# Will this change to a Trainium2 kernel pass its check?

The kernel runs 3 model parts in a row (glmedge, zamba, falcon3) on the 8 cores of one Trainium2 chip. It is written with Tile and Bass and kept as a source tree under src/, which a build step joins into one file. The check builds it, runs it in the instruction-level simulator with the race detector on, and compares the outputs with a reference. The source before the change passes.

## The change

~~~diff
--- a/src/glmedge/order.py
+++ b/src/glmedge/order.py
@@ -7,7 +7,9 @@
     for b in range(2):
         prep.transpose(k, b, 4)
         prep.statistics(k, b)
+    clock.keep(k, 14, 3)
     qkv.project(k, 0, qkv.K)
+    clock.keep(k, 12, 3)
     prep.transpose(k, 2)
     prep.statistics(k, 2)
     qkv.project(k, 0, qkv.V)
@@ -44,14 +46,14 @@
     attention.transpose(k, 1)
     clock.keep(k, 8, 5)
     attention.mix(k, 1)
+    oproj.project(k, 0)
+    oproj.residual(k, 0)
     attention.scores(k, 2)
+    oproj.hand_over(k, 0)
     attention.exponents(k, 2)
     attention.divide(k, 2)
-    clock.keep(k, 16, 5)
-    oproj.project(k, 0)
-    oproj.residual(k, 0)
+    clock.keep(k, 24, 4)
     attention.transpose(k, 2)
-    oproj.hand_over(k, 0)
     attention.mix(k, 2)
     oproj.project(k, 1)
     oproj.residual(k, 1)
~~~

## Review

The diff moves oproj.project(k, 0), oproj.residual(k, 0) and oproj.hand_over(k, 0) ahead in src/glmedge/order.py, drops one clock.keep and adds or alters others. What is the whole issue order in that file around both hunks?

~~~text
$ cat -n src/glmedge/order.py | sed -n '1,80p'
1	from src.common import clock, norm, vectors
2	from src.glmedge import attention, down, ffn, oproj, prep, qkv
3	from src.zamba import prep as zprep
4	FRONT, REAR = (0, 1), (2, 3)
5	def emit(k):
6	    clock.keep(k, 42, 3)
7	    for b in range(2):
8	        prep.transpose(k, b, 4)
9	        prep.statistics(k, b)
10	    qkv.project(k, 0, qkv.K)
11	    prep.transpose(k, 2)
12	    prep.statistics(k, 2)
13	    qkv.project(k, 0, qkv.V)
14	    qkv.project(k, 1, qkv.K)
15	    prep.double(k)
16	    prep.turn_tables(k)
17	    norm.spread(k, 0, 5, 6, 3)
18	    prep.scale_tables(k)
19	    vectors.own(k)
20	    qkv.project(k, 0, qkv.Q0)
21	    qkv.project(k, 0, qkv.Q1)
22	    qkv.values(k, 0)
23	    qkv.project(k, 1, qkv.V)
24	    qkv.rotate(k, 0)
25	    qkv.project(k, 1, qkv.Q0)
26	    attention.scores(k, 0)
27	    attention.exponents(k, 0)
28	    attention.divide(k, 0)
29	    qkv.project(k, 1, qkv.Q1)
30	    qkv.project(k, 2, qkv.K)
31	    attention.transpose(k, 0)
32	    qkv.values(k, 1)
33	    qkv.project(k, 2, qkv.V)
34	    attention.mix(k, 0)
35	    qkv.rotate(k, 1)
36	    qkv.project(k, 2, qkv.Q0)
37	    prep.own(k)
38	    attention.scores(k, 1)
39	    qkv.project(k, 2, qkv.Q1)
40	    attention.exponents(k, 1)
41	    qkv.values(k, 2)
42	    attention.divide(k, 1)
43	    qkv.rotate(k, 2)
44	    attention.transpose(k, 1)
45	    clock.keep(k, 8, 5)
46	    attention.mix(k, 1)
47	    attention.scores(k, 2)
48	    attention.exponents(k, 2)
49	    attention.divide(k, 2)
50	    clock.keep(k, 16, 5)
51	    oproj.project(k, 0)
52	    oproj.residual(k, 0)
53	    attention.transpose(k, 2)
54	    oproj.hand_over(k, 0)
55	    attention.mix(k, 2)
56	    oproj.project(k, 1)
57	    oproj.residual(k, 1)
58	    oproj.hand_over(k, 1)
59	    ffn.statistics(k, 0)
60	    for half in range(2):
61	        ffn.project(k, 0, half, (0,))
62	    oproj.project(k, 2)
63	    oproj.residual(k, 2)
64	    ffn.project(k, 0, 0, (1,))
65	    oproj.hand_over(k, 2)
66	    oproj.tell(k)
67	    ffn.project(k, 0, 1, (1,))
68	    ffn.spread(k, 0)
69	    ffn.activate(k, 0)
70	    feed(k, 1)
71	    feed(k, 2)
72	    for span in ((0,), (1,)):
73	        for half in range(2):
74	            ffn.project(k, 3, half, span)
75	    ffn.activate(k, 3)
76	    feed(k, 4)
77	    down.project(k, 0, FRONT + REAR)
78	    feed(k, 5)
79	    zprep.emit(k)
80	    down.project(k, 1, FRONT + REAR)
~~~

The order file showed attention.mix(k, 1) at line 46, then scores, exponents and divide of index 2, and oproj at lines 51, 52 and 54. From the moved oproj calls: which tiles, banks, engines and semaphores do oproj.project, residual and hand_over use in src/glmedge/oproj.py?

~~~text
$ cat -n src/glmedge/oproj.py | sed -n '1,70p'
1	from src.common import exchange, matmul, norm, stream, vectors
2	from src.common.types import AF, OP
3	from src.glmedge import plan
4	def bank(k, b):
5	    return k.bank[3 - b % 2]
6	def _squares(k, b):
7	    return k.t.sq[:, b % 2]
8	def project(k, b):
9	    s, w = k.s, stream.view(k, plan.WO, 16, 256)
10	    if b == 0:
11	        k.pe.wait_ge(s.full[plan.WO], 32)
12	    k.pe.wait_ge(s.v_act, (2, 3, 3)[b])
13	    if b == 2:
14	        k.pe.wait_ge(s.oproj_dve, 3)
15	    k.pe.wait_ge(s.recv[exchange.MIX][b], 16)
16	    heads = exchange.place(k, exchange.MIX, b)
17	    for m in range(2):
18	        pairs = [(w[:, c, m * 128:(m + 1) * 128], heads[:, c // 2, c % 2 * 128:c % 2 * 128 + 128]) for c in range(16)]
19	        last = matmul.run(k, bank(k, b)[:, m * 128:(m + 1) * 128], pairs)
20	    last.then_inc(s.oproj_pe, 1)
21	def residual(k, b):
22	    t, s, cols, ps = k.t, k.s, slice(b * 128, (b + 1) * 128), bank(k, b)
23	    k.dve.wait_ge(s.own_pool, 2)
24	    k.dve.wait_ge(s.oproj_pe, b + 1)
25	    k.dve.tensor_tensor(out=t.x1[:, :, cols], in0=ps[:, 0:256].rearrange("p (m t) -> p m t", m=2), in1=t.xT[:, :, cols], op=OP.add).then_inc(s.oproj_dve, 1)
26	    for m in range(2):
27	        k.dve.scalar_tensor_tensor(out=t.m_x1[:, b, m * 128:(m + 1) * 128], in0=ps[:, m * 128:(m + 1) * 128], scalar=t.vec[:, vectors.GM + m:vectors.GM + m + 1],
28	                                   in1=t.xTg[:, m, cols], op0=OP.mult, op1=OP.add).then_inc(s.oproj_dve, 1)
29	    k.act.wait_ge(s.oproj_dve, 3 * b + 1)
30	    if b == 2:
31	        k.act.wait_ge(s.ss_pe, 1)
32	    k.act.activation(_squares(k, b), t.x1[:, :, cols], AF.Square).then_inc(s.oproj_act, 1)
33	def hand_over(k, b):
34	    s, ps = k.s, k.bank[5][:, 480 + b:481 + b]
35	    if b == 0:
36	        k.pe.wait_ge(s.own_act, 3)
37	    k.pe.wait_ge(s.oproj_act, b + 1)
38	    norm.partial(k, _squares(k, b), ps)
39	    norm.attach(k, b + 1, ps, k.t.m_x1[:, b, 256:])
40	    k.pool.wait_ge(s.ss_dve, b + 1)
41	    exchange.send(k, exchange.X1, b, k.t.m_x1[:, b, :], s.sent)
42	def tell(k):
43	    k.pool.wait_ge(k.s.oproj_pe, 3)
44	    exchange.tell(k, 0, exchange.MIX)
~~~

oproj.py showed project 0 writing k.bank[3] (line 5) behind s.v_act >= 2 and recv MIX, residual reading that bank, hand_over writing k.bank[5] columns 480 on. From the attention calls around them in order.py: which banks, waits and engines do attention.scores, exponents, divide, transpose and mix use?

~~~text
$ cat -n src/glmedge/attention.py | sed -n '1,80p'
1	from src.common import consts, exchange, softmax
2	from src.common.types import BF16
3	from src.glmedge import config
4	def scores(k, b):
5	    t, s, n = k.t, k.s, (b + 1) * 128
6	    if b == 0:
7	        k.pe.wait_ge(s.const_pool, consts.MASKS)
8	        k.pe.wait_ge(s.prep_dve, 12)
9	    k.pe.wait_ge(s.qkv_dve, 3 * b + 3)
10	    for h in range(2):
11	        ps, u = k.bank[6 + h], 2 * b + h
12	        if b > 0:
13	            k.pe.wait_ge(s.att_act, u - 1)
14	        k.pe.matmul(ps[:, :n], t.rot[:, 1 + h, b * 128:(b + 1) * 128], t.rot[:, 0, :n], start=True, stop=False)
15	        k.pe.matmul(ps[:, n - 128:n], t.ident[:], t.mask[:], start=False, stop=True).then_inc(s.att_pe, 1)
16	def exponents(k, b):
17	    t, s, n, two = k.t, k.s, (b + 1) * 128, slice(2 * b, 2 * b + 2)
18	    k.dve.wait_ge(s.att_pe, 2 * b + 2)
19	    softmax.shift(k, k.psum[:, 6:8, 0:n], [t.stat[:, i, two] for i in range(4)], config.SCALE, s.att_max, 2 * b)
20	    k.act.wait_ge(s.att_max, 2 * b + 2)
21	    for u in (2 * b, 2 * b + 1):
22	        softmax.exponent(k, t.p[:, u, :n], k.bank[6 + u % 2][:, :n], t.stat[:, 1, u:u + 1], t.stat[:, 2, u:u + 1], config.SCALE).then_inc(s.att_act, 1)
23	def divide(k, b):
24	    t, s, n, two = k.t, k.s, (b + 1) * 128, slice(2 * b, 2 * b + 2)
25	    k.dve.wait_ge(s.att_act, 2 * b + 2)
26	    rows = [(t.p[:, u, :n], t.stat[:, 3, u:u + 1]) for u in (2 * b, 2 * b + 1)]
27	    softmax.divide(k, rows, [t.stat[:, i, two] for i in range(4)], s.att_dve, 3 * b)
28	def transpose(k, b):
29	    t, s, half = k.t, k.s, k.bank[0][:].bitcast(BF16)
30	    k.pe.wait_ge(s.prep_dve, 12)
31	    k.pe.wait_ge(s.att_pt, b)
32	    for h in range(2):
33	        k.pe.wait_ge(s.att_dve, 3 * b + h + 2)
34	        for r in range(b + 1):
35	            last = k.pe.transpose(half[:, h * 384 + r * 128:h * 384 + (r + 1) * 128], t.p[:, 2 * b + h, r * 128:(r + 1) * 128], t.ident[:])
36	    last.then_inc(s.att_tp, 1)
37	    k.act.wait_ge(s.att_tp, b + 1)
38	    k.act.copy(t.pT[:, :, 0:b + 1, b * 128:(b + 1) * 128], half[:, 0:768].rearrange("p (h r t) -> p h r t", h=2, r=3)[:, :, 0:b + 1, :]).then_inc(s.att_pt, 1)
39	def mix(k, b):
40	    t, s, ps = k.t, k.s, k.bank[1]
41	    k.pe.wait_ge(s.v_act, b + 1)
42	    k.pe.wait_ge(s.att_mix, b)
43	    k.pe.wait_ge(s.att_pt, b + 1)
44	    for h in range(2):
45	        for r in range(b + 1):
46	            last = k.pe.matmul(ps[:, h * 128:(h + 1) * 128], t.v[:, r, :], t.pT[:, h, r, b * 128:(b + 1) * 128], start=r == 0, stop=r == b)
47	    last.then_inc(s.att_pv, 1)
48	    k.act.wait_ge(s.att_pv, b + 1)
49	    k.act.copy(t.m_mix[:, b, :], ps[:, 0:256]).then_inc(s.att_mix, 1)
50	    k.pool.wait_ge(s.att_mix, b + 1)
51	    if b == 0:
52	        k.pool.wait_ge(s.entered, 16)
53	    exchange.send(k, exchange.MIX, b, t.m_mix[:, b, :], s.sent)
~~~

The look at oproj.py left open who else touches the banks it writes and the counts it waits on. From k.bank, s.v_act, own_act, own_pool and clock.keep there and in the diff: which lines of src set, bump or use them?

~~~text
$ grep -rnE 'k\.bank\[|v_act|own_act|own_pool|def keep|bank\(k' src
src/common/clock.py:1:def keep(k, n, bank):
src/common/clock.py:4:        k.pe.wait_ge(k.s.own_act, 3)
src/common/clock.py:6:        k.pe.matmul(k.bank[bank][:, 0:128], k.t.ones[:], k.t.ones[:], start=True, stop=True)
src/common/norm.py:20:    t, s, ps = k.t, k.s, k.bank[bank][:, first:first + 128 * count]
src/common/partial.py:7:        ps, before = k.bank[banks[i % len(banks)]], i - len(banks)
src/common/sems.py:5:    prep_pe prep_dve tab_dve tab_pe tab_act own_act own_pool stat_act norm_act norm_pe bc_act
src/common/sems.py:6:    qkv_pe qkv_act qkv_dve perm_pe v_act
src/common/sems.py:9:    ffn_pe ffn_dve ffn_act down_pe down_dve down_act add_pe x2_dve x2_act
src/common/sems.py:11:    cv_pe cv_act cv_dve lk_pe lk_act vd_pe vd_dve z_pe zs_dve z_dve z_act
src/zamba/link.py:6:    places = [k.bank[6][:, 0:384], k.bank[7][:, 0:256], k.bank[7][:, 256:384]]
src/zamba/link.py:13:    t, s, half = k.t, k.s, k.bank[(0, 1, 4)[r]].bitcast(BF16)
src/zamba/project.py:15:            k.pe.wait_ge(s.down_act, 6)
src/zamba/project.py:21:        matmul.run(k, k.bank[b % 2][:, j * 128:(j + 1) * 128], [(_weights(k, plan.V, c, slice(j * 128, j * 128 + 128)), _x(k, c, b)) for c in range(16)])
src/zamba/project.py:24:        matmul.run(k, k.bank[2 + b % 2][:, 0:128], [(w[:, c, :], _x(k, c, b)) for c in range(16)]).then_inc(s.zp_pe, 1)
src/zamba/project.py:39:    k.dve.tensor_tensor(out=t.u[:, 0:4, cols], in0=k.bank[b % 2][:].rearrange("p (j t) -> p j t", j=4), in1=t.bc[:, b, :].unsqueeze(1).to_broadcast([128, 4, 128]), op=OP.mult).then_inc(s.zu_dve, 1)
src/zamba/project.py:40:    k.dve.tensor_tensor(out=t.u[:, 4, cols], in0=k.bank[2 + b % 2][:, 0:128], in1=t.bc[:, b, :], op=OP.mult).then_inc(s.zu_dve, 1)
src/zamba/project.py:53:        last = matmul.run(k, k.bank[7][:, j * 128:(j + 1) * 128], [(_weights(k, plan.Z, c, slice(j * 128, j * 128 + 128)), _x(k, c, b)) for c in range(16)])
src/zamba/project.py:62:    k.dve.tensor_tensor(out=t.zs[:, b % 2, :].rearrange("p (j t) -> p j t", j=4), in0=k.bank[7].rearrange("p (j t) -> p j t", j=4),
src/zamba/dt.py:8:        k.pe.wait_ge(s.own_act, 3)
src/zamba/dt.py:11:    matmul.run(k, k.bank[4][:, 8 * b:8 * b + 8], pairs).then_inc(s.dt_pe, 1)
src/zamba/dt.py:17:        k.dve.scalar_tensor_tensor(out=t.dx[:, b, :], in0=k.bank[4][:, 8 * b:8 * b + 8], scalar=t.rs[:, 6 + b:7 + b], in1=t.heads[:, 0, :], op0=OP.mult, op1=OP.add).then_inc(s.dt_dve, 1)
src/zamba/dt.py:31:    t, s, ps = k.t, k.s, k.bank[4]
src/zamba/dt.py:49:    t, s, half = k.t, k.s, k.bank[4][:].bitcast(BF16)
src/zamba/gate.py:14:    k.dve.tensor_tensor(out=t.ga[:], in0=k.bank[4][:], in1=t.skipv[:], op=OP.add).then_inc(s.gt_dve, 1)
src/zamba/gate.py:29:    s, ps = k.s, k.bank[5][:, 384 + b:385 + b]
src/zamba/conv.py:11:        ps = k.bank[6 + i][0:64, 0:384]
src/zamba/conv.py:14:        ps = k.bank[i - 2][:, 0:384]
src/zamba/conv.py:22:    k.act.activation(th, ps, AF.Tanh, scale=config.HALF).then_inc(s.cv_act, 1)
src/zamba/conv.py:23:    k.dve.wait_ge(s.cv_act, i + 1)
src/zamba/scan.py:10:    ps, cols, row = k.bank[2 + q % 2], slice(b * 128, b * 128 + 128), slice(r * 128, r * 128 + 128)
src/zamba/scan.py:45:        out = k.bank[4][64 * (h % 2):64 * (h % 2) + 64, h // 2 * 128:h // 2 * 128 + 128]
src/zamba/prep.py:8:    k.dve.wait_ge(s.own_act, 2)
src/zamba/oproj.py:23:    t, s, cols, ps = k.t, k.s, slice(b * 128, (b + 1) * 128), k.bank[5]
src/zamba/oproj.py:39:    outputs.turn(k, 1, b, k.t.x3, k.bank[5][:])
src/glmedge/down.py:16:    partial.groups(k, b, b, span, (0, 1, 2), weights, features, (s.down_pe, s.down_act, s.down_dve))
src/glmedge/down.py:18:        k.pool.wait_ge(s.down_act, 2 * b + 2)
src/glmedge/down.py:22:    t, s, cols, ps = k.t, k.s, slice(b * 128, (b + 1) * 128), k.bank[6 + b % 2]
src/glmedge/down.py:37:    s, ps = k.s, k.bank[6 + b % 2]
src/glmedge/down.py:50:    outputs.turn(k, 0, b, k.t.x2, k.bank[5][:])
src/glmedge/attention.py:11:        ps, u = k.bank[6 + h], 2 * b + h
(79 lines in all)
~~~

attention.py showed scores on banks 6 and 7, transpose on 0 and mix on 1, apart from oproj's bank 3; the list put clock.keep's own_act wait at clock.py line 4. From clock.keep with banks 3 and 4 in the diff: when does keep wait?

~~~text
$ cat -n src/common/clock.py | sed -n '1,12p'
1	def keep(k, n, bank):
2	    k.pe.wait_ge(k.s.const_dve, 1)
3	    if bank == 5:
4	        k.pe.wait_ge(k.s.own_act, 3)
5	    for _ in range(n):
6	        k.pe.matmul(k.bank[bank][:, 0:128], k.t.ones[:], k.t.ones[:], start=True, stop=True)
~~~

The listing gave no line of the qkv module with a bank, yet qkv.K and qkv.V projections stand around the new clock.keep calls in order.py. From qkv.project in the diff: which banks and waits do the qkv projections, values and rotate use?

~~~text
$ cat -n src/glmedge/qkv.py | sed -n '1,70p'
1	from src.common import consts, matmul, stream
2	from src.common.types import AF, OP
3	from src.glmedge import plan
4	K, Q0, Q1, V = range(4)
5	def project(k, b, i):
6	    t, s, ps = k.t, k.s, k.bank[2 + b % 2]
7	    kv, q = stream.view(k, plan.WKV, 2, 16, 128), stream.view(k, plan.WQ, 16, 256)
8	    x, out = t.xg[:, :, b * 128:(b + 1) * 128], ps[:, i * 128:(i + 1) * 128]
9	    if i == K:
10	        if b == 0:
11	            k.pe.wait_ge(s.full[plan.WKV], 32)
12	        elif b == 2:
13	            k.pe.wait_ge(s.v_act, 1)
14	        k.pe.wait_ge(s.prep_dve, 4 * b + 4)
15	    elif (i, b) == (Q0, 0):
16	        k.pe.wait_ge(s.full[plan.WQ], 32)
17	    if i == V:
18	        matmul.run(k, out, [(x[:, c, :], kv[:, 1, c, :]) for c in range(16)])
19	        return
20	    w = kv[:, 0] if i == K else q[:, :, i * 128 - 128:i * 128]
21	    last = matmul.run(k, out, [(w[:, c, :], x[:, c, :]) for c in range(16)])
22	    if i < Q1:
23	        return
24	    last.then_inc(s.qkv_pe, 1)
25	    k.act.wait_ge(s.qkv_pe, b + 1)
26	    if b == 2:
27	        k.act.wait_ge(s.qkv_dve, 3)
28	    k.act.copy(t.raw[:, b % 2], ps[:, 0:384].rearrange("p (i t) -> p i t", i=3)).then_inc(s.qkv_act, 1)
29	def rotate(k, b):
30	    t, s, ps = k.t, k.s, k.bank[4]
31	    three, cols = [128, 3, 128], slice(b * 128, (b + 1) * 128)
32	    table = lambda i: t.tables[:, i, cols].unsqueeze(1).to_broadcast(three)
33	    k.pe.wait_ge(s.const_dve, consts.PERM)
34	    k.pe.wait_ge(s.tab_act, 1)
35	    k.pe.wait_ge(s.qkv_act, b + 1)
36	    k.pe.wait_ge(s.qkv_dve, 3 * b)
37	    k.pe.matmul(ps[:, 0:384], t.perm[:], t.raw[:, b % 2].rearrange("p i t -> p (i t)"), start=True, stop=True).then_inc(s.perm_pe, 1)
38	    k.dve.wait_ge(s.qkv_act, b + 1)
39	    k.dve.wait_ge(s.tab_dve, 4)
40	    k.dve.wait_ge(s.qkv_dve, 3 * b)
41	    k.dve.tensor_tensor(out=t.ra[:], in0=t.raw[:, b % 2], in1=table(0), op=OP.mult).then_inc(s.qkv_dve, 1)
42	    k.dve.wait_ge(s.perm_pe, b + 1)
43	    k.dve.tensor_tensor(out=t.rb[:], in0=ps[:, 0:384].rearrange("p (i t) -> p i t", i=3), in1=table(1), op=OP.mult).then_inc(s.qkv_dve, 1)
44	    k.dve.wait_ge(s.qkv_dve, 3 * b + 2)
45	    k.dve.tensor_tensor(out=t.rot[:, :, cols], in0=t.ra[:], in1=t.rb[:], op=OP.add).then_inc(s.qkv_dve, 1)
46	def values(k, b):
47	    k.act.wait_ge(k.s.norm_act, 2 * b + 2)
48	    k.act.activation(k.t.v[:, b, :], k.bank[2 + b % 2][:, 384:512], AF.Copy, scale=k.t.rs[:, b:b + 1]).then_inc(k.s.v_act, 1)
~~~

The listing left open what prep does on banks. From prep.transpose and prep.statistics, which stand next to the new clock.keep calls on bank 3 in order.py: which banks do they use, and where is own_act incremented?

~~~text
$ cat -n src/glmedge/prep.py | sed -n '1,70p'
1	from src.common import clock, consts, norm, vectors
2	from src.common.types import AF, BF16, OP
3	from src.glmedge import config
4	BANKS = (0, 1, 6, 7)
5	def fetch(k, b):
6	    sem = (k.s.x0, k.s.x1, k.s.x2)[b]
7	    k.sp.dma_start(out=k.t.x[:, b, :], in_=k.ins["glmedge_x"][b * 128:(b + 1) * 128, :]).then_inc(sem, 16)
8	def gain(k):
9	    t, s = k.t, k.s
10	    k.dve.wait_ge(s.early, 16)
11	    k.dve.tensor_copy(t.gainf[:], t.gain[:]).then_inc(s.tab_dve, 1)
12	def double(k):
13	    t, s = k.t, k.s
14	    k.dve.wait_ge(s.angles, 32)
15	    for to, of in ((t.cosd, t.cosn), (t.sind, t.sinn)):
16	        k.dve.tensor_copy(to[:, :, 0:64].rearrange("p b (i two) -> p b i two", two=2), of[:].unsqueeze(3).to_broadcast([128, 3, 32, 2])).then_inc(s.tab_dve, 1)
17	def transpose(k, b, fill=0):
18	    t, s = k.t, k.s
19	    chunks = t.x[:, b, :].rearrange("p (q k) -> p q k", k=16)
20	    if b == 0:
21	        k.pe.wait_ge(s.const_dve, consts.IDENT)
22	        k.dve.wait_ge(s.tab_dve, 1)
23	    k.pe.wait_ge((s.x0, s.x1, s.x2)[b], 16)
24	    for g in range(4):
25	        n, half = 4 * b + g, k.bank[BANKS[g]][:].bitcast(BF16)
26	        if n >= 4:
27	            k.pe.wait_ge(s.prep_dve, n - 3)
28	        for i in range(4):
29	            last = k.pe.transpose(half[:, i * 128:(i + 1) * 128], chunks[:, :, 4 * g + i], t.ident[:])
30	        last.then_inc(s.prep_pe, 1)
31	        clock.keep(k, fill, 3)
32	        k.dve.wait_ge(s.prep_pe, n + 1)
33	        k.dve.tensor_tensor(out=t.xg[:, 4 * g:4 * g + 4, b * 128:(b + 1) * 128], in0=half[:, 0:512].rearrange("p (i t) -> p i t", i=4),
34	                            in1=t.gainf[:, 4 * g:4 * g + 4].unsqueeze(2).to_broadcast([128, 4, 128]), op=OP.mult).then_inc(s.prep_dve, 1)
35	def statistics(k, b):
36	    k.act.wait_ge((k.s.x0, k.s.x1, k.s.x2)[b], 16)
37	    k.act.wait_ge(k.s.stat_act, b)
38	    k.act.activation(k.t.junk[:], k.t.x[:, b, :], AF.Square, accum_out=k.t.ss[:, b:b + 1]).then_inc(k.s.stat_act, 1)
39	    k.act.wait_ge(k.s.stat_act, b + 1)
40	    k.act.wait_ge(k.s.const_dve, consts.IDENT)
41	    norm.root(k, slice(b, b + 1), config.FEATURES, config.EPS, 2 * b)
42	def scale_tables(k):
43	    k.dve.wait_ge(k.s.tab_act, 1)
44	    k.dve.wait_ge(k.s.bc_act, 3)
45	    rows = k.t.bc[:, 0:3, :].rearrange("p b t -> p (b t)").unsqueeze(1).to_broadcast([128, 2, 384])
46	    k.dve.tensor_tensor(out=k.t.tables[:], in0=k.t.tables[:], in1=rows, op=OP.mult).then_inc(k.s.tab_dve, 1)
47	def turn_tables(k):
48	    t, s, half = k.t, k.s, k.bank[4][:].bitcast(BF16)
49	    k.pe.wait_ge(s.tab_dve, 3)
50	    for i, of in enumerate((t.cosd, t.sind)):
51	        for b in range(3):
52	            last = k.pe.transpose(half[:, (3 * i + b) * 128:(3 * i + b + 1) * 128], of[:, b, :], t.ident[:])
53	    last.then_inc(s.tab_pe, 1)
54	    k.act.wait_ge(s.tab_pe, 1)
55	    k.act.copy(t.tables[:].rearrange("p i (q b) -> p i b q", b=3), half[:, 0:768].rearrange("p (i b q) -> p i b q", i=2, b=3)).then_inc(s.tab_act, 1)
56	def own(k):
57	    t, s, half = k.t, k.s, k.bank[5][:].bitcast(BF16)
58	    k.pe.wait_ge(s.small, vectors.SMALL)
59	    for m in range(2):
60	        for b in range(3):
61	            k.pe.transpose(half[:, m * 384 + b * 128:m * 384 + (b + 1) * 128], t.xown[:, b, m * 128:(m + 1) * 128], t.ident[:])
62	    vectors.turn(k, half[:, 768:800], half[:, 800:928])
63	    k.act.wait_ge(s.vec_pe, 1)
64	    k.act.copy(t.vec[:], half[:, 768:800]).then_inc(s.own_act, 1)
65	    k.act.copy(t.xT[:], half[:, 0:768].rearrange("p (m t) -> p m t", m=2)).then_inc(s.own_act, 1)
66	    k.act.copy(t.wdt[:], half[:, 800:928].rearrange("p (c k) -> p k c", c=8)).then_inc(s.own_act, 1)
67	    k.pool.wait_ge(s.own_act, 2)
68	    for m in range(2):
69	        k.pool.tensor_scalar(out=t.xTg[:, m, :], in0=t.xT[:, m, :], scalar1=t.vec[:, vectors.GM + m:vectors.GM + m + 1], scalar2=None, op0=OP.mult).then_inc(s.own_pool, 1)
~~~

clock.py showed the own_act wait belongs to bank 5 alone; qkv.py showed block 1 in bank 3 (closed by v_act at 2) and rotate in bank 4; prep.py showed own_act at lines 64 to 66. The early oproj writes x1, m_x1 and sq: where are these, and the tiles scores(2) and mix(2) read, placed, and where does WO load?

~~~text
$ grep -rnE '["'"'"' (.](m_x1|sq|x1|m_mix|xTg|junk|pT|rot|raw|ra|rb)["'"'"':, =)]|plan\.WO|\bWO\b|X1\b|\bMIX\b|def (send|place|partial|attach|spread|shift|divide|enter|tell)' src
src/common/norm.py:19:def spread(k, n, bank, ready, count=1, first=0):
src/common/norm.py:28:def partial(k, squares, out, last=True):
src/common/norm.py:34:def attach(k, count, ps, message):
src/common/outputs.py:15:def send(k, i, b):
src/common/arena.py:19:def place(nc):
src/common/exchange.py:2:MIX, X1, PART, X2, ZPART = range(5)
src/common/exchange.py:3:KIND = ("mix", "x1", "part", "x2", "zpart")
src/common/exchange.py:12:    ("m_mix", "message", 0, [128, 3, 256], BF16), ("m_x1", "message", 1536, [128, 3, 258], BF16),
src/common/exchange.py:15:def place(k, kind, b):
src/common/exchange.py:19:def enter(k):
src/common/exchange.py:27:def send(k, kind, b, message, sent):
src/common/exchange.py:33:def tell(k, c, kind):
src/common/sems.py:4:    const_dve const_pool early angles small vec_pe x0 x1 x2
src/common/softmax.py:2:def shift(k, scores, stat, scale, sem, before):
src/common/softmax.py:8:def divide(k, rows, stat, sem, before):
src/build.py:181:    def place(name):
src/zamba/project.py:30:def spread(k, b):
src/glmedge/down.py:53:def tell(k):
src/glmedge/plan.py:4:    ("xT", "state", 0, [128, 2, 384], BF16), ("xTg", "state", 1536, [128, 2, 384], F32), ("x1", "state", 4608, [128, 2, 384], F32),
src/glmedge/plan.py:6:    ("p", "keys", 0, [128, 6, 384], BF16), ("pT", "keys", 4608, [128, 2, 3, 384], BF16), ("junk", "keys", 9216, [128, 2048], BF16),
src/glmedge/plan.py:8:    ("tables", "scratch", 0, [128, 2, 384], F32), ("raw", "scratch", 3072, [128, 2, 3, 128], BF16),
src/glmedge/plan.py:9:    ("ra", "scratch", 5632, [128, 3, 128], F32), ("rb", "scratch", 7168, [128, 3, 128], F32), ("rot", "scratch", 8704, [128, 3, 384], BF16),
src/glmedge/plan.py:12:    ("sq", "scratch", 11776, [128, 2, 2, 128], BF16),
src/glmedge/plan.py:14:WKV, WQ, WO, WGU, WD = 0, 1, 2, (3, 6), (9, 10, 0)
src/glmedge/attention.py:23:def divide(k, b):
src/glmedge/attention.py:53:    exchange.send(k, exchange.MIX, b, t.m_mix[:, b, :], s.sent)
src/glmedge/ffn.py:10:    k.act.wait_ge(k.s.recv[exchange.X1][b], 16)
src/glmedge/ffn.py:11:    norm.gathered(k, 3 + b, exchange.sums(k, exchange.X1, b), config.FEATURES, config.EPS)
src/glmedge/ffn.py:12:def spread(k, b):
src/glmedge/ffn.py:27:        k.pe.wait_ge(s.recv[exchange.X1][b], 16)
src/glmedge/ffn.py:28:    x, w = exchange.place(k, exchange.X1, b), stream.area(k, plan.WGU[up], 3, 16, 768)
src/glmedge/loads.py:14:    to, of = stream.view(k, plan.WO, 16, 256), _w(k, "w_o").rearrange("(k p) c -> p k c", p=128)
src/glmedge/loads.py:15:    return [(plan.WO, None, [(to[:, a:a + 8, :], of[:, a:a + 8, :]) for a in (0, 8)])] + _halves(k, plan.WGU[0], "w_gate")
src/glmedge/loads.py:17:    k.sp.wait_ge(k.s.recv[exchange.X1][2], 16)
src/glmedge/prep.py:6:    sem = (k.s.x0, k.s.x1, k.s.x2)[b]
src/glmedge/prep.py:23:    k.pe.wait_ge((s.x0, s.x1, s.x2)[b], 16)
src/glmedge/prep.py:36:    k.act.wait_ge((k.s.x0, k.s.x1, k.s.x2)[b], 16)
src/glmedge/oproj.py:9:    s, w = k.s, stream.view(k, plan.WO, 16, 256)
src/glmedge/oproj.py:11:        k.pe.wait_ge(s.full[plan.WO], 32)
src/glmedge/oproj.py:15:    k.pe.wait_ge(s.recv[exchange.MIX][b], 16)
(44 lines in all)
~~~

plan.py lines 4 to 12 put x1 in state at 4608, rot in scratch at 8704 for 2304 bytes, sq at 11776; plan.py line 14 has WO as slot 2; exchange.py line 12 has m_x1 at 1536 after m_mix. The rest of the placements is unseen: which tile shares x1, sq, m_mix or m_x1 bytes?

~~~text
$ cat -n src/glmedge/plan.py | sed -n '1,24p'
1	from src.common.types import BF16, F32
2	PLAN = [
3	    ("x", "gather", 12384, [128, 3, 2048], BF16), ("xg", "gather", 24768, [128, 16, 384], BF16),
4	    ("xT", "state", 0, [128, 2, 384], BF16), ("xTg", "state", 1536, [128, 2, 384], F32), ("x1", "state", 4608, [128, 2, 384], F32),
5	    ("x2", "state", 7680, [128, 2, 384], BF16), ("hid", "message", 12928, [128, 6, 384], BF16),
6	    ("p", "keys", 0, [128, 6, 384], BF16), ("pT", "keys", 4608, [128, 2, 3, 384], BF16), ("junk", "keys", 9216, [128, 2048], BF16),
7	    ("cosd", "keys", 13312, [128, 3, 128], BF16), ("sind", "keys", 14080, [128, 3, 128], BF16), ("stat", "keys", 14848, [128, 4, 6], F32),
8	    ("tables", "scratch", 0, [128, 2, 384], F32), ("raw", "scratch", 3072, [128, 2, 3, 128], BF16),
9	    ("ra", "scratch", 5632, [128, 3, 128], F32), ("rb", "scratch", 7168, [128, 3, 128], F32), ("rot", "scratch", 8704, [128, 3, 384], BF16),
10	    ("v", "scratch", 11008, [128, 3, 128], BF16),
11	    ("gs", "scratch", 0, [128, 2, 768], F32), ("silu", "scratch", 12800, [128, 3, 768], F32),
12	    ("sq", "scratch", 11776, [128, 2, 2, 128], BF16),
13	]
14	WKV, WQ, WO, WGU, WD = 0, 1, 2, (3, 6), (9, 10, 0)
15	FULL_WD = (32, 32, 64)
~~~

exchange.py lines 2, 3, 12, 15, 27 and 33 define the kinds, message place, send and tell. The earlier oproj.hand_over(0) sends X1 before mix(2) in the new order. Where do received X1 and MIX blocks lie, and what guards a send into a peer?

~~~text
$ cat -n src/common/exchange.py | sed -n '1,50p'
1	from src.common.types import BF16, F32, GROUPS, I32
2	MIX, X1, PART, X2, ZPART = range(5)
3	KIND = ("mix", "x1", "part", "x2", "zpart")
4	TO_EACH = (False, False, True, False, True)
5	WIDTH = (256, 258, 258, 258, 258)
6	BYTES = 3 * 3 * 8 * 258 * 2
7	SPARE = 12384
8	CREDITS = 2
9	PLAN = [
10	    ("g_mix", "gather", 0, [128, 3, 8, 256], BF16), ("g_x2", "gather", 0, [128, 3, 8, 258], BF16),
11	    ("g_x1", "gather", 12384, [128, 3, 8, 258], BF16), ("g_part", "gather", 24768, [128, 3, 8, 258], BF16),
12	    ("m_mix", "message", 0, [128, 3, 256], BF16), ("m_x1", "message", 1536, [128, 3, 258], BF16),
13	    ("m_x2", "message", 3104, [128, 3, 258], BF16), ("m_part", "message", 4672, [128, 2, 8, 258], BF16),
14	]
15	def place(k, kind, b):
16	    return (k.t.g_mix, k.t.g_x1, k.t.g_part, k.t.g_x2, k.t.g_part)[kind][:, b]
17	def sums(k, kind, b):
18	    return place(k, kind, b)[:, :, 256:258].bitcast(F32).rearrange("p r o -> p (r o)")
19	def enter(k):
20	    k.pool.remote_sem_update_broadcast(k.s.entered, k.s.told, bir_kernel_barrier=GROUPS)
21	def to_all(k, out, message, here, sent):
22	    k.pool.remote_dma_broadcast_einops(out.bitcast(I32), message.bitcast(I32), remote_sem=here, local_sem=sent, repeat="R p c -> S p R c")
23	def to_columns(k, out, message, here, sent):
24	    k.pool.remote_dma_broadcast_einops(out.bitcast(I32), message.bitcast(I32), remote_sem=here, local_sem=sent, repeat="R p c -> S p (R c)")
25	def to_each(k, out, message, here, sent):
26	    k.pool.remote_dma_broadcast_einops(out.bitcast(I32), message.bitcast(I32), remote_sem=here, local_sem=sent, rearrange="R p S c -> S p R c")
27	def send(k, kind, b, message, sent):
28	    out, here = place(k, kind, b)[:, :, 0:message.shape[-1]], k.s.recv[kind][b]
29	    if TO_EACH[kind]:
30	        to_each(k, out, message, here, sent)
31	    else:
32	        to_all(k, out, message, here, sent)
33	def tell(k, c, kind):
34	    k.pool.remote_sem_update_broadcast(k.s.credit[c], k.s.told, release=[place(k, kind, b) for b in range(3)])
~~~

norm.partial and norm.attach are called by hand_over in oproj.py lines 38 and 39, and loads.py line 15 lists the WO load with the w_gate halves. Which semaphores and engines do partial and attach take, and do they wait on anything scores(2) or exponents(2) gives?

~~~text
$ cat -n src/common/norm.py | sed -n '1,50p'
1	from src.common.types import AF, F32
2	TABLE = "natural_log_exp_and_others"
3	PLAN = [
4	    ("ss", "state", 13824, [128, 12], F32), ("rs", "state", 13888, [128, 12], F32), ("eight", "state", 13952, [128, 8], F32),
5	    ("bc", "state", 9216, [128, 6, 128], F32),
6	]
7	def eps_tile(k, eps):
8	    return {1e-6: k.t.eps6, 1e-5: k.t.eps5}[eps]
9	def gathered(k, n, parts, width, eps):
10	    k.act.wait_ge(k.s.norm_act, 3 * n - 3)
11	    k.act.activation(k.t.eight[:], parts, AF.Copy, accum_out=k.t.ss[:, n:n + 1]).then_inc(k.s.norm_act, 1)
12	    root(k, slice(n, n + 1), width, eps, 3 * n - 2)
13	def root(k, cols, width, eps, before):
14	    t, s = k.t, k.s
15	    k.act.wait_ge(s.norm_act, before)
16	    k.act.activation(t.rs[:, cols], t.ss[:, cols], AF.Ln, bias=eps_tile(k, eps)[:], scale=1.0 / width).then_inc(s.norm_act, 1)
17	    k.act.wait_ge(s.norm_act, before + 1)
18	    k.act.activation(t.rs[:, cols], t.rs[:, cols], AF.Exp, scale=-0.5).then_inc(s.norm_act, 1)
19	def spread(k, n, bank, ready, count=1, first=0):
20	    t, s, ps = k.t, k.s, k.bank[bank][:, first:first + 128 * count]
21	    k.pe.wait_ge(s.norm_act, ready)
22	    k.pe.wait_ge(s.bc_act, n)
23	    for i in range(count):
24	        last = k.pe.matmul(ps[:, i * 128:(i + 1) * 128], t.rs[:, n + i:n + i + 1].to_broadcast([128, 128]), t.identf[:], start=True, stop=True)
25	    last.then_inc(s.norm_pe, count)
26	    k.act.wait_ge(s.norm_pe, n + count)
27	    k.act.copy(t.bc[:, n % 6:n % 6 + count, :], ps.rearrange("p (i t) -> p i t", i=count)).then_inc(s.bc_act, count)
28	def partial(k, squares, out, last=True):
29	    blocks = squares.shape[1]
30	    for m in range(blocks):
31	        ins = k.pe.matmul(out, squares[:, m, :], k.t.ones[:, 0:1], start=m == 0, stop=m == blocks - 1)
32	    if last:
33	        ins.then_inc(k.s.ss_pe, 1)
34	def attach(k, count, ps, message):
35	    k.dve.wait_ge(k.s.ss_pe, count)
36	    k.dve.tensor_copy(message.bitcast(F32), ps).then_inc(k.s.ss_dve, 1)
~~~

loads.py line 14 gives WO its destination and line 17 shows an sp wait on recv X1 block 2. oproj.project(0) now sits before scores(2) on PE. Does the WO load wait on anything issued after that place, in the lines of loads.py?

~~~text
$ cat -n src/glmedge/loads.py | sed -n '1,50p'
1	from src.common import exchange, stream
2	from src.glmedge import plan
3	def _w(k, name):
4	    return k.ins["glmedge_" + name]
5	def first(k):
6	    to = stream.view(k, plan.WKV, 2, 16, 128)
7	    kv = (plan.WKV, None, [(to[:, i], _w(k, n).rearrange("(p k) c -> p k c", k=16)) for i, n in enumerate(("w_k", "w_v"))])
8	    to, of = stream.view(k, plan.WQ, 16, 256), _w(k, "w_q").rearrange("(p k) c -> p k c", k=16)
9	    return [kv, (plan.WQ, None, [(to[:, a:a + 8, :], of[:, a:a + 8, :]) for a in (0, 8)])]
10	def _halves(k, first, name):
11	    to, of = stream.area(k, first, 3, 16, 768), _w(k, name).rearrange("(k p) c -> p k c", p=128)
12	    return [(first + i, None, [(to[:, a:a + 4, :], of[:, a:a + 4, :]) for a in (8 * i, 8 * i + 4)]) for i in range(2)]
13	def early(k):
14	    to, of = stream.view(k, plan.WO, 16, 256), _w(k, "w_o").rearrange("(k p) c -> p k c", p=128)
15	    return [(plan.WO, None, [(to[:, a:a + 8, :], of[:, a:a + 8, :]) for a in (0, 8)])] + _halves(k, plan.WGU[0], "w_gate")
16	def late(k):
17	    k.sp.wait_ge(k.s.recv[exchange.X1][2], 16)
18	    out, of = _halves(k, plan.WGU[1], "w_up"), _w(k, "w_down").rearrange("(j p) c -> p j c", p=128)
19	    for i, free in enumerate((None, None, (k.s.qkv_pe, 3))):
20	        to = stream.view(k, plan.WD[i], 2, 2048)
21	        out.append((plan.WD[i], free, [(to[:, j], of[:, 2 * i + j]) for j in range(2)]))
22	    return out
~~~

plan.py lines 4 to 12 keep sq clear of v and rot; norm.py shows partial and attach need nothing from exponents(2); loads.py gives WO no free condition, though the issuer of early() is unread. Do the bank 4 fill and the early oproj block stay ordered when the check runs?

## Verdict

1. The change adds fills in bank 3, moves the 16-matmul fill on bank 5 to 24 on bank 4, and puts oproj 0 around scores(2).
2. Bank 3 fills: qkv.py line 6 gives block 0 bank 2; block 1 opens bank 3 later on PE. Closed.
3. Bank 4: the last earlier reader on the lines read is DVE in rotate(2), qkv.py line 43, increment 8 of qkv_dve. scores(2) waits for 9 (attention.py line 9), ahead of the fill on PE. Closed. This weighs most, since clock.py guards bank 5 alone. Later users in ffn.py are unread; PE order likely covers them.
4. Bank 3 in project(0): v_act at 2 follows the ACT copy and values(1), both readers of block 1. Closed.
5. Bytes: v ends at 11008 + 3*128*2 = 11776, where sq starts; x1 and m_x1 overlap no tile of the three lists read (plan.py, exchange.py, norm.py). Tiles of other lists are unread.
6. g_x1 overlays x at 12384. A sender needs MIX 0 from its peers; each peer sends it after transpose(2) on PE and statistics(2) on ACT. Closed.
7. Cycles: PE now waits for MIX 0 and WO before scores(2). MIX 0 is sent at order.py line 34, and WO has no free condition (loads.py line 15). residual(0) and attach need project(0), own_pool and partial; partial follows scores(2), which needs exponents(1) and rotate(2), both issued earlier. Pool order is unchanged. The issuer of early() stays open, likely harmless.
8. Outcome: likely passes.

Forecast: passes.

## The check

~~~text
tile_stack_glmedge_zamba_falcon3.py: 46 modules, 1648 lines
Relative error of output 0 in the simulator: 4.443e-03
Relative error of output 1 in the simulator: 6.791e-03
Relative error of output 2 in the simulator: 7.878e-03
1 passed
~~~

## What the pass rests on

The check answered yes: the changed kernel passed, so the bank 4 fill and the early oproj block stayed ordered. The pass does not show why. The choice weighed most is that the bank 4 fill stands after scores(2), whose qkv_dve wait covers the DVE read in rotate(2). Does the kernel fail when that fill goes just before scores(2)?

clock.keep waits for own_act on bank 5 alone, so the fill on bank 4 rests on its place after scores(2). There PE waits for qkv_dve at 9 (attention.py line 9), past increment 8, the DVE read of bank 4 in rotate(2) (qkv.py line 43). Placed before scores(2), the fill follows project(0), whose v_act and recv waits likely do not cover that read. PE then writes bank 4 with nothing ordering it after DVE, which should be a data race.

~~~diff
--- a/src/glmedge/order.py
+++ b/src/glmedge/order.py
@@ -48,11 +48,11 @@
     attention.mix(k, 1)
     oproj.project(k, 0)
     oproj.residual(k, 0)
+    clock.keep(k, 24, 4)
     attention.scores(k, 2)
     oproj.hand_over(k, 0)
     attention.exponents(k, 2)
     attention.divide(k, 2)
-    clock.keep(k, 24, 4)
     attention.transpose(k, 2)
     attention.mix(k, 2)
     oproj.project(k, 1)
~~~

The race detector likely stops the run with RaceCondition on PSUM bank 4: the PE fill against the DVE tensor_tensor of rotate(2), even if the MIX wait makes the read finish earlier in time.

~~~text
tile_stack_glmedge_zamba_falcon3.py: 46 modules, 1648 lines
E   concourse.bass_interp.WorkerRaceCondition: Worker process crashed during simulation: 1 (exit code 1), 2 (exit code 1), 3 (exit code 1), 4 (exit code 1), 5 (exit code 1), 6 (exit code 1), 7 (exit code 1), 8 (exit code 1)
E   Worker 1 raised bass_rust.PsumBankConflict: PSUM bank conflict (core 0): PE WRITE(psum) and the earlier DVE READ(psum) both use PSUM bank 4, partitions 0-31, and nothing orders them: the earlier instruction is DVE instruction #46 and engine PE is only synchronized with DVE instructions through #44. Two engines may not access one 2048-byte PSUM bank within the same 32-partition quadrant at the same time, reads included and whether or not their bytes overlap (here partitions 0-127 on DVE and 0-127 on PE): the bank is one single-ported RAM per partition and the hardware does not arbitrate. On trn2 the NEFF runs to completion and NRT reports TRAINIUM_NC_ERROR_TYPE_PSUM_COLLISION (NRT_EXEC_COMPLETED_WITH_ERR, code 1004), a colliding read can return corrupted data and a colliding Activation or DVE write is mostly dropped; measured for every pairing of a PE write, an Activation read or write and a DVE read or write in one block, clean across quadrants and across banks. Order the two with a semaphore wait, or put them on different banks. (neuron-cc's scheduler fences such pairs, in a pas
E   Prior Instruction I-916 : DVE TensorTensor wait:S[perm_pe]>=3 out=[dt.float32@timed_kernel/rb_146_set:[[384, 128], [1, 384]]] in=[dt.float32@psum_set+2048:[[4096, 128], [1, 384]], dt.float32@timed_kernel/tables_143_set+640:[[768, 128], [0, 3], [1, 128]]] op=AluOpType.mult  update:S[qkv_dve]++1 layer=timed_kernel
E   Current Instruction I-993 :  PE Matmult wait:S[const_dve]>=1 out=[dt.float32@psum_set+2048:[[4096, 128], [1, 128]]] in=[dt.bfloat16@timed_kernel/ones_98_set:[[128, 128], [1, 128]], dt.bfloat16@timed_kernel/ones_98_set:[[128, 128], [1, 128]]] start_tensor_calc=True stop_tensor_calc=True tile_size=(128, 128) tile_position=(0, 0)  layer=timed_kernel
E   Prior READ AP: PhysicalAccessPattern(ap=[[4096, 128], [1, 384]], offset=2048, dtype=dt.float32, dynamic_ap_info=None, memref='psum', memsetref='psum_set', shape_register=None, bass_ap=None)
E   Current WRITE AP: PhysicalAccessPattern(ap=[[4096, 128], [1, 128]], offset=2048, dtype=dt.float32, dynamic_ap_info=None, memref='psum', memsetref='psum_set', shape_register=None, bass_ap=None)
E   Prior Instruction Traceback:
E     File "test_sim_stack_glmedge_zamba_falcon3.py", line 1161, in test_tile_stack_glmedge_zamba_falcon3
E       _rtest()
E     File "test_sim_stack_glmedge_zamba_falcon3.py", line 867, in test_tile_stack_glmedge_zamba_falcon3
E       _ret = tile_stack_glmedge_zamba_falcon3_kernel(tc, ins, outs)
E     File "src/main.py:16, in tile_stack_glmedge_zamba_falcon3_kernel
E       schedule__run(tc, ins, outs)
E     File "src/schedule.py:149, in schedule__run
E       glmedge_order__emit(k)
E     File "src/glmedge/order.py:45, in glmedge_order__emit
E       glmedge_qkv__rotate(k, 2)
E     File "src/glmedge/qkv.py:43, in glmedge_qkv__rotate
E       k.dve.tensor_tensor(out=t.rb[:], in0=ps[:, 0:384].rearrange("p (i t) -> p i t", i=3), in1=table(1), op=common_types__OP.mult).then_inc(s.qkv_dve, 1)
E   Current Instruction Traceback:
E     File "test_sim_stack_glmedge_zamba_falcon3.py", line 1161, in test_tile_stack_glmedge_zamba_falcon3
E       _rtest()
E     File "test_sim_stack_glmedge_zamba_falcon3.py", line 867, in test_tile_stack_glmedge_zamba_falcon3
E       _ret = tile_stack_glmedge_zamba_falcon3_kernel(tc, ins, outs)
E     File "src/main.py:16, in tile_stack_glmedge_zamba_falcon3_kernel
E       schedule__run(tc, ins, outs)
E     File "src/schedule.py:149, in schedule__run
E       glmedge_order__emit(k)
E     File "src/glmedge/order.py:51, in glmedge_order__emit
E       common_clock__keep(k, 24, 4)
E     File "src/common/clock.py:6, in common_clock__keep
E       k.pe.matmul(k.bank[bank][:, 0:128], k.t.ones[:], k.t.ones[:], start=True, stop=True)
E   (The other workers' errors are in this exception's `raised`, and on stderr.)
1 failed
~~~

## Why

In src/glmedge/order.py the changed kernel places clock.keep(k, 24, 4) after attention.scores(k, 2). There PE has waited for qkv_dve at 9, while the DVE read of bank 4 in rotate(2), src/glmedge/qkv.py line 43, gives increment 8. With only that fill moved ahead of scores(2), the run failed at this pair: the read was DVE instruction 46, and PE was synchronized with DVE only through 44. The move also passed hand_over(0) and its oproj_act wait, so the two waits are not separated; nor are the early oproj calls or the bank 3 fills isolated.

The try expected RaceCondition; worker 1 raised PsumBankConflict.

In these runs a PE fill into a bank that another engine had read held where a PE wait before it covered that read, and failed where none did.

Read before the verdict: src/glmedge/order.py:1-80, src/glmedge/oproj.py:1-70, src/glmedge/attention.py:1-80, src/common/clock.py:1-12, src/glmedge/qkv.py:1-70, src/glmedge/prep.py:1-70, src/glmedge/plan.py:1-24, src/common/exchange.py:1-50, src/common/norm.py:1-50, src/glmedge/loads.py:1-50.
